# Will this change to a Trainium2 kernel pass its check?

The kernel runs 3 model parts in a row (wan, longf, mobilellm) on the 8 cores of one Trainium2 chip. It is written with Tile and Bass and kept as a source tree under src/, which a build step joins into one file. The check builds it, runs it in the instruction-level simulator with the race detector on, and compares the outputs with a reference. The source before the change passes.

## The change

~~~diff
--- a/src/schedule.py
+++ b/src/schedule.py
@@ -14,14 +14,14 @@
 from src.wan import weights as w_weights
 from src.wan.tokens import own, rows_of
 FIRST, LAST = w_plan.STAGES[0], m_plan.STAGES[-1]
-GROUPS_OF_LOADS = ("load_a", "load_c0", "load_x0", "load_x1", "load_b", "load_c", "load_d", "load_e", "load_f", "load_g", "load_h", "load_i", "load_j", "load_k")
+GROUPS_OF_LOADS = ("load_a", "load_c0", "load_x0", "load_x1", "load_b", "load_c", "load_d", "load_e", "load_f", "load_g", "load_h", "load_i", "load_j", "load_k", "load_l")
 def begin(kit):
     sync, act = (kit.nc.sync, kit.pid_sp), (kit.nc.scalar, kit.pid_act)
     with section(kit, "loads") as s:
         norm.load(kit, s, 0, sync, act)
         mod.load_cond(kit, s, kit.nc.scalar)
         s.prefetch(2, kit.nc.scalar)
-        norm.load(kit, s, 1, sync)
+        norm.load(kit, s, 1, act)
         mod.load_vectors(kit, s, kit.nc.sync)
         consts.load_halves(kit, s, kit.nc.sync)
         w_bias.load(kit, s)
--- a/src/wan/mod.py
+++ b/src/wan/mod.py
@@ -3,7 +3,7 @@
 from src.common.lines import section
 from src.wan import config as C
 def load_cond(kit, s, engine):
-    s.load("load_a", kit.sb["cond_row"], [(kit.sb["cond_row"][:], kit.ins["wan_cond"][:, :])], engine)
+    s.load("load_l", kit.sb["cond_row"], [(kit.sb["cond_row"][:], kit.ins["wan_cond"][:, :])], engine)
 def load_vectors(kit, s, engine):
     sb, ins = kit.sb, kit.ins
     rows, blocks = sb["vec_rows"], lambda x: x.rearrange("(a b) -> a b", b=128)
@@ -31,23 +31,24 @@
     s.dve.did(nc.vector.tensor_copy(rows, psum_out.rearrange("p (a f) -> p a f", a=parts)))
 def add_up(kit, s, rows, psum):
     return s.pe.did(kit.nc.tensor.matmul(psum, lhsT=rows, rhs=kit.sb["halves"][:], start=True, stop=True))
-def vectors(kit, s):
-    nc, sb, (pe, dve, act) = kit.nc, kit.sb, (s.pe, s.dve, s.act)
-    cond, vecs = kit.bank(7)[:, 0:3], kit.bank16(6)[:, 0:93]
+def condition(kit, s):
+    nc, sb, (pe, act), cond = kit.nc, kit.sb, (s.pe, s.act), kit.bank(7)[:, 0:3]
     for k in range(3):
         last = nc.tensor.matmul(cond[:, k:k + 1], lhsT=sb["cond_row"][0:1, k * 128:k * 128 + 128], rhs=sb["ones_sq"][0:1, 0:1], start=True, stop=True)
     act.after(pe, pe.did(last))
     act.did(nc.scalar.activation(sb["cond"][:], cond, ACT.Silu))
     s.finish(act, kit.ps[3])
-    pe.did(nc.tensor.transpose(vecs, sb["vec_rows"][:, :], sb["ident"][0:93, 0:93]))
-    dve.after(pe)
-    dve.did(nc.vector.tensor_copy(sb["vecs"][:], vecs))
-    s.finish(dve, sb["vecs"], kit.ps[3])
-    pe.after(act)
-    s.finish(pe, sb["cond_row"], sb["vec_rows"], sb["ident"], sb["ones_sq"])
+    s.finish(pe, sb["cond_row"], sb["ones_sq"])
+def vectors(kit, s):
+    nc, sb, vecs = kit.nc, kit.sb, kit.bank16(6)[:, 0:93]
+    s.dve.after(s.pe, s.pe.did(nc.tensor.transpose(vecs, sb["vec_rows"][:, :], sb["ident"][0:93, 0:93])))
+    s.dve.did(nc.vector.tensor_copy(sb["vecs"][:], vecs))
+    s.finish(s.dve, sb["vecs"], kit.ps[3])
+    s.finish(s.pe, sb["vec_rows"], sb["ident"])
 def first(kit, s):
     sb = kit.sb
     cols, rows = kit.bank(5)[:, 0:12], kit.bank(4)[0:12, 0:128]
+    s.pe.after(s.act, 1)
     partial(kit, s, ["w_mod_a0", "w_mod_a1"], 2, range(12), cols)
     rows_out(kit, s, sb["mod_a"][:], cols, sb["mod_a_row"][:], rows)
     s.finish(s.dve, sb["mod_a"], sb["mod_a_row"], kit.ps[2])
--- a/src/wan/norm.py
+++ b/src/wan/norm.py
@@ -36,11 +36,12 @@
             def divide(i):
                 dve.after(act, ends[i])
                 normalize(s, tile(kit, i), tile(kit, i), st[i][:, 18:19], st[i][:, 20:21])
-            mod.vectors(kit, s)
+            mod.condition(kit, s)
             nc.scalar.preload_act_table_set(EXP_SET)
             warm(kit, s, 2, 8)
             look(0)
             look(1, 0)
+            mod.vectors(kit, s)
             mod.first(kit, s)
             s.sp.after(dve)
             s.prefetch(2)
@@ -75,7 +76,7 @@
             last = kit.nc.tensor.transpose(self.psum(b, k)[:, a * 128:(a + 1) * 128], tile(kit, 2 * b + a)[:, k * 128:(k + 1) * 128], kit.sb["ident"][:])
         self.turned[b, k] = pe.did(last)
     def modulate(self, b, k):
-        nc, sb, line, p = self.kit.nc, self.kit.sb, self.s.act if k % 5 in (0, 2) else self.s.dve, self.psum(b, k)
+        nc, sb, line, p = self.kit.nc, self.kit.sb, self.s.act if (k % 5 in (0, 2) if b else k < 8) else self.s.dve, self.psum(b, k)
         scale, shift, out = sb["mod"][:, 12 + k:13 + k], sb["mod"][:, k:k + 1], sb[f"h_t{b}"][:, k, :]
         line.after(self.s.pe, self.turned[b, k])
         if line is self.s.dve:
~~~

## Review

No result has been printed yet. The change moves the second token load to the activation queue, gives cond_row its own load semaphore, splits vectors, and reassigns modulate engines. How does src/schedule.py order the loads and what does begin set up?

~~~text
$ cat -n src/schedule.py | sed -n '1,80p'
1	from contextlib import ExitStack
2	from src import landing
3	from src.common import consts
4	from src.common.arena import Arena
5	from src.common.base import BF, POOL, SP, Kit
6	from src.common.exchange import collect, on_rank0
7	from src.common.lines import section
8	from src.common.stream import Stream
9	from src.longf import attend as l_attend, down as l_down, enter as l_enter, output as l_output, plan as l_plan, up as l_up
10	from src.longf import weights as l_weights
11	from src.mobilellm import attend as m_attend, down as m_down, enter as m_enter, output as m_output, plan as m_plan
12	from src.mobilellm import up as m_up, weights as m_weights
13	from src.wan import attention as w_attention, bias as w_bias, cross, cross_output, down, memkv, mod, norm, plan as w_plan, qkv, up
14	from src.wan import weights as w_weights
15	from src.wan.tokens import own, rows_of
16	FIRST, LAST = w_plan.STAGES[0], m_plan.STAGES[-1]
17	GROUPS_OF_LOADS = ("load_a", "load_c0", "load_x0", "load_x1", "load_b", "load_c", "load_d", "load_e", "load_f", "load_g", "load_h", "load_i", "load_j", "load_k")
18	def begin(kit):
19	    sync, act = (kit.nc.sync, kit.pid_sp), (kit.nc.scalar, kit.pid_act)
20	    with section(kit, "loads") as s:
21	        norm.load(kit, s, 0, sync, act)
22	        mod.load_cond(kit, s, kit.nc.scalar)
23	        s.prefetch(2, kit.nc.scalar)
24	        norm.load(kit, s, 1, sync)
25	        mod.load_vectors(kit, s, kit.nc.sync)
26	        consts.load_halves(kit, s, kit.nc.sync)
27	        w_bias.load(kit, s)
28	        w_bias.load_gains(kit, s)
29	def late_loads(kit):
30	    with section(kit, "late loads") as s:
31	        w_bias.load_late(kit, s, kit.nc.sync)
32	        s.load("load_e", kit.sb["x_own"], own(kit.sb["x_own"], kit.ins["wan_x"], kit.pid_sp))
33	def wan_layer(kit, y0):
34	    nc = kit.nc
35	    consts.build(kit)
36	    begin(kit)
37	    norm.measure(kit)
38	    qkv.queries(kit)
39	    qkv.keys(kit)
40	    qkv.values(kit)
41	    late_loads(kit)
42	    w_attention.run(kit)
43	    with memkv.share(kit):
44	        pass
45	    mod.spread(kit)
46	    with section(kit, "cross gain") as s:
47	        w_bias.load_gain(kit, s)
48	    cross.run(kit)
49	    cross_output.run(kit)
50	    with section(kit, "longf loads") as s:
51	        w_bias.load_down(kit, s)
52	        l_enter.load(kit, s, nc.sync)
53	        m_enter.load(kit, s, nc.sync)
54	    up.run(kit)
55	    down.send(kit, 0)
56	    m_enter.load_weights(kit)
57	    l_enter.vectors(kit)
58	    l_enter.row_sums(kit)
59	    l_enter.hand_over(kit, [y0[:, 0:768]], lambda r: [(0, rows_of(y0[:, 0:768], kit.sb["y0_lo"], r))])
60	    m_enter.fold_attention(kit)
61	    down.send(kit, 1)
62	def longf_layer(kit, y0):
63	    l_attend.run(kit)
64	    with m_enter.spread(kit, [y0[:, 768:1536]], lambda r: [(0, rows_of(y0[:, 768:1536], kit.sb["y0_hi"], r))]):
65	        with section(kit, "longf rows") as s:
66	            ready, taken = l_output.run(kit, s)
67	            m_enter.tables(kit, s)
68	            hidden = l_up.run(kit, s, ready, taken)
69	            l_down.run(kit, s, hidden)
70	def mobilellm_layer(kit, y0):
71	    y1 = kit.nc.dram_tensor("y1_whole", list(kit.outs[1].shape), BF)
72	    with collect(kit, [y1[:, :]], lambda r: [(0, l_down.rows_of(kit, y1, r))]):
73	        pass
74	    m_enter.residual(kit)
75	    m_attend.run(kit)
76	    store_whole(kit, 0, y0, range(0, 1024, 512))
77	    m_output.run(kit)
78	    m_up.run(kit)
79	    store_whole(kit, 1, y1, range(0, 640, 320))
80	    m_down.run(kit)
~~~

The lines showed begin loading tokens, cond_row, prefetch, tokens again, then vectors, halves and biases, with fourteen names in GROUPS_OF_LOADS. Which code in src/wan/norm.py loads, measures, turns and modulates, and which waits does it hold?

~~~text
$ cat -n src/wan/norm.py | sed -n '1,80p'
1	from src.common import consts
2	from src.common.base import ACT, ALU, EXP_SET
3	from src.common.lines import section
4	from src.common.norms import moments, normalize, rsqrt, stats
5	from src.common.warm import warm
6	from src.wan import config as C, mod
7	from src.wan.tokens import half
8	def load(kit, s, piece, *queues):
9	    x = kit.sb[f"x_half{piece}"]
10	    for i, (engine, pid) in enumerate(queues):
11	        s.load(f"load_x{piece}", x, half(x, kit.ins["wan_x"], pid % 2, 2 * piece, 2)[i::len(queues)], engine)
12	def load_rope(kit, s, engine, pid):
13	    for name in ("cos", "sin"):
14	        s.load("load_d", kit.sb[name], half(kit.sb[name], kit.ins[f"wan_{name}"], pid % 2, 0, 4), engine)
15	def tile(kit, i):
16	    return kit.sb[f"x_half{i // 2}"][:, i % 2, :]
17	def measure(kit):
18	    nc, sb = kit.nc, kit.sb
19	    with mod.spread_first(kit):
20	        with section(kit, "wan modulation a, norm") as s:
21	            act, dve = s.act, s.dve
22	            st = [sb["ln_stat"][:, 21 * i:21 * i + 21] for i in range(C.TILES)]
23	            ends = {}
24	            def look(i, other=None):
25	                for c in range(3):
26	                    stats(s, tile(kit, i), st[i], c, 3)
27	                    if c == 0 and other is not None:
28	                        mean, rstd = st[other][:, 18:19], st[other][:, 20:21]
29	                        dve.after(act, ends[other])
30	                        act.after(dve, dve.did(nc.vector.tensor_scalar(out=mean, in0=mean, scalar1=rstd, scalar2=-1.0, op0=ALU.mult, op1=ALU.mult)))
31	                        act.did(nc.scalar.activation(tile(kit, other), tile(kit, other), ACT.Identity, scale=rstd, bias=mean))
32	                moments(s, st[i], 3)
33	                act.after(dve)
34	                rsqrt(s, st[i][:, 20:21], st[i][:, 19:20], "eps6")
35	                ends[i] = act.n
36	            def divide(i):
37	                dve.after(act, ends[i])
38	                normalize(s, tile(kit, i), tile(kit, i), st[i][:, 18:19], st[i][:, 20:21])
39	            mod.vectors(kit, s)
40	            nc.scalar.preload_act_table_set(EXP_SET)
41	            warm(kit, s, 2, 8)
42	            look(0)
43	            look(1, 0)
44	            mod.first(kit, s)
45	            s.sp.after(dve)
46	            s.prefetch(2)
47	            load_rope(kit, s, nc.sync, kit.pid_sp)
48	            s.load("load_b", sb["mem"], [(sb["mem"][:], kit.ins["wan_mem"][:, :])])
49	            consts.load_pick(kit, s, nc.sync, kit.pid_sp)
50	            look(2, 1)
51	            s.finish(act, sb["x_half0"])
52	            look(3)
53	            divide(2)
54	            divide(3)
55	            s.finish(dve, sb["x_half1"])
56	            s.finish(act, sb["ln_stat"], sb["eps6"])
57	            s.finish(s.pe, sb["heat"], kit.ps[1])
58	class Turned:
59	    def __init__(self, kit, s):
60	        self.kit, self.s, self.turned, self.emptied = kit, s, {}, {}
61	    def begin(self):
62	        kit, s = self.kit, self.s
63	        warm(kit, s, 4, 14)
64	        ready = mod.apply_first(kit, s, kit.bank(7)[:, 0:24])
65	        s.act.after(s.dve, ready)
66	        s.dve.after(s.dve, ready)
67	        s.refill(s.dve, ready, "w_cq1")
68	    def psum(self, b, k):
69	        return self.kit.bank16(4 * b + k % 4)[:, 0:256]
70	    def turn(self, b, k):
71	        kit, pe = self.kit, self.s.pe
72	        if k >= 4:
73	            pe.after(*self.emptied[b, k - 4])
74	        for a in range(2):
75	            last = kit.nc.tensor.transpose(self.psum(b, k)[:, a * 128:(a + 1) * 128], tile(kit, 2 * b + a)[:, k * 128:(k + 1) * 128], kit.sb["ident"][:])
76	        self.turned[b, k] = pe.did(last)
77	    def modulate(self, b, k):
78	        nc, sb, line, p = self.kit.nc, self.kit.sb, self.s.act if k % 5 in (0, 2) else self.s.dve, self.psum(b, k)
79	        scale, shift, out = sb["mod"][:, 12 + k:13 + k], sb["mod"][:, k:k + 1], sb[f"h_t{b}"][:, k, :]
80	        line.after(self.s.pe, self.turned[b, k])
~~~

The lines of src/schedule.py gave the order of the loads but not the bodies of mod. What do the functions of src/wan/mod.py wait for, which banks do they use, and which tiles do they finish?

~~~text
$ cat -n src/wan/mod.py | sed -n '1,80p'
1	from src.common.base import ACT, ALU, BF
2	from src.common.exchange import gather
3	from src.common.lines import section
4	from src.wan import config as C
5	def load_cond(kit, s, engine):
6	    s.load("load_a", kit.sb["cond_row"], [(kit.sb["cond_row"][:], kit.ins["wan_cond"][:, :])], engine)
7	def load_vectors(kit, s, engine):
8	    sb, ins = kit.sb, kit.ins
9	    rows, blocks = sb["vec_rows"], lambda x: x.rearrange("(a b) -> a b", b=128)
10	    s.load("load_a", rows, [
11	        (rows[0:72, :], blocks(ins["wan_b_mod"][:])), (rows[72:89, :], blocks(ins["wan_b_up"][0:2176])),
12	        (rows[89:90, :], blocks(ins["wan_b_up"][2112:2240])), (rows[90:93, :], blocks(ins["wan_b_v"][:])),
13	    ], engine)
14	def partial(kit, s, names, per, blocks, psum, last_of_all=True):
15	    views = [s.weights(n) for n in names]
16	    for b in blocks:
17	        for k in range(3):
18	            w = views[k // per][:, k % per, b * 128:b * 128 + 128]
19	            last = kit.nc.tensor.matmul(psum[:, b:b + 1], lhsT=w, rhs=kit.sb["cond"][:, k:k + 1], start=k == 0, stop=k == 2)
20	    s.pe.did(last)
21	    for n in names if last_of_all else ():
22	        s.drop(n, hold=True)
23	def rows_out(kit, s, cols, psum, rows, psum_out):
24	    nc, parts = kit.nc, rows.shape[1]
25	    s.dve.after(s.pe)
26	    s.dve.did(nc.vector.tensor_copy(cols, psum))
27	    s.pe.after(s.dve)
28	    for i in range(parts):
29	        last = nc.tensor.transpose(psum_out[:, 128 * i:128 * i + 128], cols[:, 12 * i:12 * i + 12], kit.sb["ident_f"][:])
30	    s.dve.after(s.pe, s.pe.did(last))
31	    s.dve.did(nc.vector.tensor_copy(rows, psum_out.rearrange("p (a f) -> p a f", a=parts)))
32	def add_up(kit, s, rows, psum):
33	    return s.pe.did(kit.nc.tensor.matmul(psum, lhsT=rows, rhs=kit.sb["halves"][:], start=True, stop=True))
34	def vectors(kit, s):
35	    nc, sb, (pe, dve, act) = kit.nc, kit.sb, (s.pe, s.dve, s.act)
36	    cond, vecs = kit.bank(7)[:, 0:3], kit.bank16(6)[:, 0:93]
37	    for k in range(3):
38	        last = nc.tensor.matmul(cond[:, k:k + 1], lhsT=sb["cond_row"][0:1, k * 128:k * 128 + 128], rhs=sb["ones_sq"][0:1, 0:1], start=True, stop=True)
39	    act.after(pe, pe.did(last))
40	    act.did(nc.scalar.activation(sb["cond"][:], cond, ACT.Silu))
41	    s.finish(act, kit.ps[3])
42	    pe.did(nc.tensor.transpose(vecs, sb["vec_rows"][:, :], sb["ident"][0:93, 0:93]))
43	    dve.after(pe)
44	    dve.did(nc.vector.tensor_copy(sb["vecs"][:], vecs))
45	    s.finish(dve, sb["vecs"], kit.ps[3])
46	    pe.after(act)
47	    s.finish(pe, sb["cond_row"], sb["vec_rows"], sb["ident"], sb["ones_sq"])
48	def first(kit, s):
49	    sb = kit.sb
50	    cols, rows = kit.bank(5)[:, 0:12], kit.bank(4)[0:12, 0:128]
51	    partial(kit, s, ["w_mod_a0", "w_mod_a1"], 2, range(12), cols)
52	    rows_out(kit, s, sb["mod_a"][:], cols, sb["mod_a_row"][:], rows)
53	    s.finish(s.dve, sb["mod_a"], sb["mod_a_row"], kit.ps[2])
54	    s.finish(s.pe, sb["cond"], sb["ident_f"])
55	def rows(kit, name):
56	    flat = lambda x: x[:].rearrange("p a f -> p (a f)")
57	    return flat(kit.sb[f"{name}_rows"]), flat(kit.sb[f"{name}_row"])
58	def spread_first(kit):
59	    return gather(kit, [rows(kit, "mod_a")], "R p f -> S (R p) f")
60	def apply_first(kit, s, psum):
61	    nc, sb = kit.nc, kit.sb
62	    add_up(kit, s, sb["mod_a_rows"][:, 0, :], psum)
63	    s.dve.after(s.pe)
64	    s.dve.did(nc.vector.tensor_tensor(out=sb["mod"][:, 0:24], in0=psum, in1=sb["vecs"][:, 0:24], op=ALU.add))
65	    s.dve.after(s.dve)
66	    return s.dve.did(nc.vector.tensor_scalar(out=sb["mod"][:, 12:24], in0=sb["mod"][:, 12:24], scalar1=1.0, scalar2=None, op0=ALU.add))
67	def second(kit, s, cols, half):
68	    partial(kit, s, ["w_mod_b0", "w_mod_b1", "w_mod_b2"], 1, range(12 * half, 12 * half + 12), cols, half == 1)
69	def second_out(kit, s, cols, psum):
70	    sb = kit.sb
71	    rows_out(kit, s, sb["mod_b"][:], cols, sb["mod_b_row"][:], psum)
72	    s.finish(s.dve, sb["mod_b"], sb["mod_b_row"], kit.ps[2], kit.ps[3])
73	    s.finish(s.pe, sb["cond"], sb["ident_f"])
74	def sums(kit, s):
75	    nc, sb, psum = kit.nc, kit.sb, kit.bank(6)[:, 0:48]
76	    for i in range(2):
77	        add_up(kit, s, sb["mod_b_rows"][:, i, :], psum[:, 24 * i:24 * i + 24])
78	    s.dve.after(s.pe)
79	    order = lambda x, names: x.rearrange(f"p ({names} b) -> p t i b", t=2, i=2)
80	    n = s.dve.did(nc.vector.tensor_tensor(
~~~

The lines of src/schedule.py use section from src/common/lines.py for several groups of loads. How do load, did, after, finish and prefetch count and wait there?

~~~text
$ cat -n src/common/lines.py | sed -n '1,80p'
1	from contextlib import contextmanager
2	class Line:
3	    def __init__(self, engine, sem):
4	        self.engine, self.sem, self.n = engine, sem, 0
5	    def did(self, inst, by=1):
6	        inst.then_inc(self.sem, by)
7	        self.n += by
8	        return self.n
9	    def after(self, line, n=None):
10	        self.engine.wait_ge(line.sem, line.n if n is None else n)
11	class Section:
12	    def __init__(self, kit):
13	        nc, sem = kit.nc, kit.sems
14	        self.kit, self.done, self.loaded, self.read, self.groups, self.touched, self.recent = kit, {}, {}, {}, {}, {}, []
15	        self.pe, self.dve, self.act = Line(nc.tensor, sem["pe"]), Line(nc.vector, sem["dve"]), Line(nc.scalar, sem["act"])
16	        self.pool, self.sp = Line(nc.gpsimd, sem["pool"]), Line(nc.sync, sem["sp"])
17	    def finish(self, line, *tensors, n=None):
18	        self.done.setdefault((line.sem, line.n if n is None else n), []).extend(t[:] for t in tensors)
19	    def claim(self, line, *tensors):
20	        line.engine.clobber_nop([line.engine.lower_ap(t[:]) for t in tensors])
21	    def touch(self, line, *banks):
22	        for bank in banks:
23	            self.touched[line.sem, bank // 2] = line.n
24	    def load(self, group, tensor, parts, engine=None, reads=()):
25	        engine = engine or self.kit.nc.sync
26	        sem = self.kit.sems[group]
27	        entry = self.groups.setdefault(group, [sem, 0, []])
28	        for dst, src in parts:
29	            engine.dma_start(out=dst, in_=src).then_inc(sem, 16)
30	            entry[1] += 16
31	        entry[2] += [tensor, *reads]
32	    def weights(self, name, line=None):
33	        stream = self.kit.stream
34	        slot = stream.slot(name)
35	        if slot in self.loaded:
36	            (line or self.pe).engine.wait_ge(stream.sems[slot], self.loaded[slot])
37	        return stream.get(name)
38	    def drop(self, name, line=None, n=None, hold=False):
39	        stream, line = self.kit.stream, line or self.pe
40	        self.read[stream.slot(name)] = (line, line.n if n is None else n)
41	        stream.release(name)
42	        if not hold:
43	            self.refill()
44	    def release(self, name):
45	        self.kit.stream.release(name)
46	    def refill(self, line=None, n=None, upto=None, pace=None):
47	        stream = self.kit.stream
48	        if line:
49	            self.sp.after(line, n)
50	        while (slot := stream.free(upto)) is not None:
51	            if slot in self.read:
52	                self.sp.after(*self.read[slot])
53	            if pace and len(self.recent) >= pace:
54	                self.sp.engine.wait_ge(*self.recent[-pace])
55	            self.loaded[slot] = stream.issue(self.loaded.get(slot, 0))
56	            self.recent.append((stream.sems[slot], self.loaded[slot]))
57	    def prefetch(self, count, engine=None):
58	        stream = self.kit.stream
59	        for _ in range(count):
60	            slot = stream.free(None)
61	            self.loaded[slot] = stream.issue(engine=engine)
62	    def keep(self, *names, line=None):
63	        stream, line = self.kit.stream, line or self.pe
64	        for name in names:
65	            self.read[stream.slot(name)] = (line, line.n)
66	    def close(self):
67	        stream = self.kit.stream
68	        for slot, (line, n) in self.read.items():
69	            if slot not in self.loaded:
70	                self.finish(line, stream.slots[slot], n=n)
71	        for (sem, pair), n in self.touched.items():
72	            self.done.setdefault((sem, n), []).append(self.kit.ps[pair][:])
73	        for line in (self.pe, self.dve, self.act, self.pool, self.sp):
74	            if line.n:
75	                self.done.setdefault((line.sem, line.n), [])
76	        for sem, n, tensors in self.groups.values():
77	            self.done.setdefault((sem, n), []).extend(t[:] for t in tensors)
78	        for slot, n in self.loaded.items():
79	            self.done.setdefault((stream.sems[slot], n), []).append(stream.slots[slot][:])
80	@contextmanager
~~~

The lines showed that after waits for the count it is given, or else for the line's current count, and that load counts 16 for each part into a group semaphore. Hazards so far: look(0) with activation against the split vectors, bank sharing in modulate, and the new semaphore load_l. How does section open and close?

~~~text
$ cat -n src/common/lines.py | sed -n '80,150p'
80	@contextmanager
81	def section(kit, name):
82	    s = Section(kit)
83	    with kit.tc.tile_critical(name=name, done=s.done):
84	        yield s
85	        s.close()
~~~

The lines of src/wan/norm.py showed modulate choosing an engine by k and waiting on turned, with the rest of its body beyond line 80. What do emptied, the second wait and the finish of Turned look like?

~~~text
$ cat -n src/wan/norm.py | sed -n '77,130p'
77	    def modulate(self, b, k):
78	        nc, sb, line, p = self.kit.nc, self.kit.sb, self.s.act if k % 5 in (0, 2) else self.s.dve, self.psum(b, k)
79	        scale, shift, out = sb["mod"][:, 12 + k:13 + k], sb["mod"][:, k:k + 1], sb[f"h_t{b}"][:, k, :]
80	        line.after(self.s.pe, self.turned[b, k])
81	        if line is self.s.dve:
82	            n = line.did(nc.vector.tensor_scalar(out=out, in0=p, scalar1=scale, scalar2=shift, op0=ALU.mult, op1=ALU.add))
83	        else:
84	            n = line.did(nc.scalar.activation(out, p, ACT.Identity, scale=scale, bias=shift))
85	        self.emptied[b, k] = (line, n)
86	        self.s.touch(line, 4 * b + k % 4)
87	    def run(self, b, ahead, step):
88	        for k in range(C.KT + ahead):
89	            if k < C.KT:
90	                self.turn(b, k)
91	                step()
92	            if k >= ahead:
93	                self.modulate(b, k - ahead)
94	    def wait(self, b):
95	        for line in (self.s.act, self.s.dve):
96	            self.s.pe.after(line, max(n for (tiles, _), (by, n) in self.emptied.items() if tiles == b and by is line))
97	    def finish(self):
98	        s, sb = self.s, self.kit.sb
99	        s.finish(s.pe, sb["x_half0"], sb["x_half1"], sb["ident"], sb["halves"], sb["mod_a_rows"], sb["heat"])
100	        s.finish(s.dve, sb["mod"], sb["vecs"], sb["h_t0"], sb["h_t1"])
101	        s.finish(s.act, sb["h_t0"], sb["h_t1"])
102	def rope_tables(kit, s):
103	    nc, sb = kit.nc, kit.sb
104	    for a in range(2):
105	        s.dve.did(nc.vector.tensor_copy(sb["cos2"][:, :, :, a], sb["cos"][:]))
106	        s.dve.did(nc.vector.tensor_scalar(out=sb["sin2"][:, :, :, a], in0=sb["sin"][:], scalar1=-1.0 if a == 0 else 1.0, scalar2=None, op0=ALU.mult))
107	    s.finish(s.dve, sb["cos"], sb["sin"])
~~~

The lines of src/wan/norm.py showed wait(b) waiting for the highest count of both lines. The lines of src/schedule.py import src/wan/plan.py. At which stages do its tiles begin and end, since look(0) now precedes the transpose of vec_rows?

~~~text
$ cat -n src/wan/plan.py | sed -n '1,60p'
1	from src.common.base import BF, F32
2	from src.wan.config import D, G, H, HALF, HEADS, HT, KT, TILES
3	STAGES = ["w_mod", "w_ln", "w_q", "w_qkv", "w_attn", "w_mix", "w_o", "w_cq", "w_cross", "w_co", "w_up", "w_down", "w_out"]
4	BUFFERS = [
5	    ("cond_row", [1, 384], BF, "w_mod", "w_mod"), ("cond", [128, 3], BF, "w_mod", "w_attn"),
6	    ("vec_rows", [93, 128], BF, "w_mod", "w_mod"), ("vecs", [128, 93], F32, "w_mod", "w_up"),
7	    ("mod_a", [128, 12], F32, "w_mod", "w_mod"), ("mod_a_row", [12, 1, 128], F32, "w_mod", "w_q"), ("mod_a_rows", [96, 1, 128], F32, "w_mod", "w_q"),
8	    ("mod_b", [128, 24], F32, "w_qkv", "w_qkv"), ("mod_b_row", [12, 2, 128], F32, "w_qkv", "w_attn"), ("mod_b_rows", [96, 2, 128], F32, "w_qkv", "w_attn"),
9	    ("gate_rows", [12, 2, 128], BF, "w_qkv", "w_attn"),
10	    ("mod", [128, 72], F32, "w_mod", "w_co"),
11	    ("mem", [128, D], BF, "w_mod", "w_qkv"), ("mem_t", [128, KT, 128], BF, "w_qkv", "w_qkv"),
12	    ("mk", [128, G], BF, "w_qkv", "w_qkv"), ("memkv", [128, 6, 128], BF, "w_qkv", "w_o"),
13	    ("memkv_all", [128, 8, 6, 128], BF, "w_qkv", "w_cross"),
14	    ("brow", [128, D], BF, "w_attn", "w_cq"), ("brow_g", [128, 768], BF, "w_mod", "w_qkv"),
15	    ("g_q", [128, G], BF, "w_mod", "w_qkv"), ("g_k", [128, G], BF, "w_mod", "w_qkv"), ("g_ck", [128, G], BF, "w_mod", "w_qkv"),
16	    ("g_cq", [128, D], BF, "w_attn", "w_cq"),
17	    *((f"x_half{j}", [128, 2, D], BF, "w_mod", "w_q") for j in range(2)), ("ln_stat", [128, 84], F32, "w_ln", "w_ln"), *((f"h_t{b}", [128, KT, 256], BF, "w_q", "w_qkv") for b in range(2)),
18	    ("cos", [128, TILES, 64], BF, "w_mod", "w_q"), ("sin", [128, TILES, 64], BF, "w_mod", "w_q"),
19	    ("cos2", [128, TILES, 64, 2], BF, "w_q", "w_qkv"), ("sin2", [128, TILES, 64, 2], BF, "w_q", "w_qkv"),
20	    ("raw", [128, 2, G], BF, "w_q", "w_qkv"), ("rope_a", [128, 2, G], BF, "w_q", "w_qkv"), ("rope_b", [128, 2, G], BF, "w_q", "w_qkv"),
21	    ("rot", [128, 2, TILES, G], BF, "w_q", "w_qkv"), ("square", [128, 512], BF, "w_q", "w_cq"),
22	    ("ssq", [128, 9], F32, "w_q", "w_qkv"), ("sum_row", [9, 128], F32, "w_qkv", "w_qkv"), ("sum_rows", [72, 128], F32, "w_qkv", "w_qkv"),
23	    ("rstd", [128, 9], F32, "w_qkv", "w_qkv"), ("stat", [128, 64], F32, "w_o", "w_co"),
24	    ("diag8", [128, 8, 128], BF, "w_qkv", "w_qkv"), ("diag4", [128, 4, 128], BF, "w_o", "w_cross"), ("diag_m", [128, 128], BF, "w_qkv", "w_qkv"),
25	    *((f"k_{o}{h}", [128, 512], BF, "w_qkv", "w_attn") for h in range(HEADS) for o in ("own", "oth")),
26	    ("v_own", [128, TILES, G], BF, "w_qkv", "w_attn"), ("v_oth", [128, TILES, G], BF, "w_qkv", "w_attn"),
27	    *((f"q_t{h}", [128, 512], BF, "w_qkv", "w_attn") for h in range(HEADS)),
28	    ("prob_wide", [128, 3, 1024], BF, "w_attn", "w_attn"), ("prob_t_wide", [128, 3, 1024], BF, "w_attn", "w_attn"),
29	    ("diag", [128, 3, 2, 128], BF, "w_attn", "m_attn"), ("att_stat", [128, 24], F32, "w_attn", "m_attn"),
30	    *((f"mix{h}", [128, 8, 64], BF, "w_attn", "w_mix") for h in range(3)), *((f"mix_all{h}", [128, 8, 64], BF, "w_attn", "w_o") for h in range(3)),
31	    ("x_own", [128, D], BF, "w_attn", "w_o"), ("gate2", [128, D], BF, "w_attn", "w_o"), ("gate5", [128, D], BF, "w_attn", "l_o"),
32	    ("x1", [128, D], F32, "w_o", "w_up"), ("b_co", [128, D], BF, "w_attn", "w_o"), ("b_down", [128, D], BF, "w_up", "w_up"), ("x1_b", [128, D], BF, "w_o", "w_o"), *((f"x1_t{c}", [128, 4, 128], BF, "w_o", "w_cq") for c in range(3)),
33	    ("q2", [128, D], BF, "w_o", "w_cq"), *((f"q2_t{c}", [128, 4, 128], BF, "w_o", "w_cross") for c in range(3)), ("cq", [128, 4], F32, "w_o", "w_cross"),
34	    ("p2", [128, H, 256], BF, "w_o", "w_cross"), ("p2_t", [128, 2 * H, 128], BF, "w_o", "w_cross"),
35	    *((f"cmix{c}", [128, 4, 128], BF, "w_o", "w_co") for c in range(3)), ("x2", [128, D], F32, "w_co", "l_o"),
36	    ("x2_h", [128, D], BF, "w_co", "w_co"), *((f"h2{o}{c}", [128, 4, 128], BF, "w_co", "w_up") for c in range(3) for o in ("", "_oth")),
37	    ("hid", [128, HT, 256], BF, "w_up", "l_o"), ("x2g", [128, 384], F32, "w_down", "l_o"),
38	    *((f"part{i}{o}", [128, HALF], BF, "w_down", "l_o") for i in range(2) for o in ("", "_oth")),
39	    *((f"y0_{h}", [128, HALF], BF, "w_down", "l_down") for h in ("lo", "hi")),
40	]
~~~

The lines of src/wan/plan.py name stages as strings, and schedule.py imports Arena from src/common/arena.py. How does that file turn stages into offsets and which lines let two tiles share bytes?

~~~text
$ grep -rnE . src/common/arena.py
1:from src.common.base import BF, F32, U8, nbytes
2:ARENA_BYTES = 206 * 1024
3:RING_SLOTS, SLOT_BYTES = 20, 6144
4:PAD = 64
5:FAR = 5
6:def round_up(n):
7:    return (n + PAD - 1) // PAD * PAD
8:def plan(rows, stages, base):
9:    for far in range(FAR, 0, -1):
10:        out = place(rows, stages, base, far)
11:        if not isinstance(out, str):
12:            return out
13:    raise AssertionError(out)
14:def place(rows, stages, base, far):
15:    at = {s: i for i, s in enumerate(stages)}
16:    size_of = lambda r: round_up(nbytes(r[1], r[2]))
17:    life = lambda r: at[r[4]] - at[r[3]] + 1
18:    todo = sorted(rows, key=lambda r: (life(r) < len(stages), -life(r) * size_of(r), r[0]))
19:    placed, out = [], {}
20:    for name, shape, dtype, first, last in todo:
21:        lo, hi, size = at[first], at[last], round_up(nbytes(shape, dtype))
22:        assert lo <= hi and name not in out, name
23:        best = None
24:        for offset in sorted({0, *(o + s for o, s, _, _ in placed), *(o - size for o, _, _, _ in placed)}):
25:            if offset < 0 or offset + size > base:
26:                continue
27:            gap = far
28:            for o, s, a, b in placed:
29:                if o < offset + size and offset < o + s:
30:                    gap = min(gap, a - hi if a > hi else lo - b)
31:            if gap > 0 and (best is None or gap > best[0]):
32:                best = (gap, offset)
33:        if not best:
34:            return f"{name}: no {size} bytes at {first}..{last}"
35:        placed.append((best[1], size, lo, hi))
36:        out[name] = (best[1], shape, dtype)
37:    return out
38:class Arena:
39:    def __init__(self, ctx, nc, rows, groups, stages):
40:        region = ctx.enter_context(nc.sbuf_tensor("arena", [128, ARENA_BYTES], U8))
(58 lines in all)
~~~

Line 31 of src/common/arena.py keeps the offset with the largest gap. The lines of src/wan/norm.py import the statistics from src/common/norms.py. Do stats and moments of look(0) wait for the tensor engine, and which engine writes ln_stat first?

~~~text
$ cat -n src/common/norms.py | sed -n '1,30p'
1	from src.common.base import ACT, ALU
2	def rsqrt(s, out, x, eps, scale=1.0):
3	    act = s.act
4	    act.did(act.engine.activation(out, x, ACT.Ln, bias=s.kit.sb[eps][0:x.shape[0], :], scale=scale))
5	    act.after(act)
6	    return act.did(act.engine.activation(out, out, ACT.Exp, scale=-0.5))
7	def rsqrt_once(s, out, x, eps, scale=1.0):
8	    return s.act.did(s.act.engine.activation(out, x, ACT.Abs_reciprocal_sqrt, bias=s.kit.sb[eps][0:x.shape[0], :], scale=scale))
9	def stats(s, x, st, c, chunks):
10	    n = x.shape[1] // chunks
11	    return s.dve.did(s.dve.engine.bn_stats(out=st[:, 6 * c:6 * c + 6], in_=x[:, c * n:(c + 1) * n]))
12	def moments(s, st, chunks):
13	    s.dve.after(s.dve)
14	    end = 6 * chunks
15	    return s.dve.did(s.dve.engine.bn_aggr(out=st[:, end:end + 2], in_=st[:, 0:end].rearrange("p (c s) -> p c s", s=6)))
16	def normalize(s, out, x, mean, rstd):
17	    return s.dve.did(s.dve.engine.tensor_scalar(out=out, in0=x, scalar1=mean, scalar2=rstd, op0=ALU.subtract, op1=ALU.mult))
~~~

Lines 9 to 15 of src/common/norms.py showed bn_stats, on the vector engine, writing ln_stat with no wait for the tensor engine. By plan.py and arena.py, ln_stat likely lies on cond_row when far is 1. What do the docs say about ordering inside a tile_critical body?

~~~text
$ grep -rnE 'tile_critical.*(order|wait|inside|body|sync)|inside a critical|critical body|(does not|no) (order|sync).*critical' docs
(library or docs, not printed)
~~~

The lines of src/wan/norm.py import warm from src/common/warm.py, and warm stands between the condition and look(0). Does it increment a count of the tensor engine or make another engine wait for it?

~~~text
$ cat -n src/common/warm.py | sed -n '1,12p'
1	def warm(kit, s, bank, count):
2	    for _ in range(count):
3	        kit.nc.tensor.matmul(kit.bank(bank), lhsT=kit.sb["ident"][:], rhs=kit.sb["heat"][:], start=True, stop=True)
~~~

Warm holds matmuls without counts. The grep of the docs pointed to docs/trainium-docs/programming-models/02-tile.md, where line 118 says that Tile adds no waits between the instructions of a section's body. How does that page treat waits between the instructions of one body?

~~~text
$ cat -n docs/trainium-docs/programming-models/02-tile.md | sed -n '116,176p'
(library or docs, not printed)
~~~

Line 118 of that page showed that Tile puts no waits of its own between the instructions of one body, so it does not order bn_stats after the matmuls of the same section. The placement likely puts ln_stat on cond_row when far is 1, and the split moved the vector engine's wait behind look(0) and look(1, 0).

## Verdict

1. The change puts x_half1 on the activation queue, gives cond_row the semaphore load_l, delays the vec_rows transpose until after look(0) and look(1, 0), and gives activation k < 8 of b = 0.
2. Loads: load() counts each part, and done lists both groups. Closed.
3. mod.first: pe.after(act, 1) follows the Silu, the first activation increment. Closed.
4. modulate: turn waits for emptied[b, k - 4]; wait(b) takes both lines' highest counts. Closed.
5. Memory: cond_row lives in w_mod, ln_stat in w_ln (plan.py lines 5, 17), so arena.py may overlap them. When far is 1, which is first fit, cond_row (768 bytes) and ln_stat (336, rounded to 384) likely start at the same offset.
6. Before, dve.after(pe) in vectors (mod.py line 43) followed the cond_row matmuls and preceded bn_stats of look(0). Now that wait comes after both looks. stats has no wait for the tensor engine, and warm has none.
7. Tile adds no waits between the instructions of one section's body, and both accesses stand in the same body. The bn_stats write to ln_stat is therefore unordered with the matmuls' read of cond_row. This weighs most: data race. The offsets remain likely, since no output prints them.

Forecast: data race.

## The check

~~~text
tile_stack_wan_longf_mobilellm.py: 49 modules, 2643 lines
E   concourse.bass_interp.WorkerRaceCondition: Worker process crashed during simulation: 1 (exit code 1), 2 (exit code 1), 3 (exit code 1), 4 (exit code 1), 5 (exit code 1), 6 (exit code 1), 7 (exit code 1), 8 (exit code 1)
E   Worker 1 raised bass_rust.RaceCondition: Single-core race (core 0)
E   WRITE(timed_kernel/ln_stat_287) without proper synchronization with prior op READ(timed_kernel/cond_row_279) which is PE instruction #1, but this WRITE is only synchronized with PE instructions through #0.
E   Prior Instruction I-378 :  PE Matmult wait:S[dve]>=6 out=[dt.float32@ps3_set+512:[[1024, 128], [1, 1]]] in=[dt.bfloat16@timed_kernel/ones_sq_143_set:[[128, 1], [1, 1]], dt.bfloat16@timed_kernel/cond_row_279_set:[[384, 1], [1, 128]]] start_tensor_calc=True stop_tensor_calc=True tile_size=(32, 128) tile_position=(0, 0)  layer=timed_kernel
E   Current Instruction I-392 : DVE BNStats wait:S[dve]>=8 out=[dt.float32@timed_kernel/ln_stat_287_set:[[84, 128], [1, 6]]] in=[dt.bfloat16@timed_kernel/x_half0_158_set:[[3072, 128], [1, 512]]]  update:S[dve]++1 layer=timed_kernel
E   Prior READ AP: PhysicalAccessPattern(ap=[[384, 1], [1, 128]], offset=0, dtype=dt.bfloat16, dynamic_ap_info=None, memref='timed_kernel/cond_row_279', memsetref='timed_kernel/cond_row_279_set', shape_register=None, bass_ap=None)
E   Current WRITE AP: PhysicalAccessPattern(ap=[[84, 128], [1, 6]], offset=0, dtype=dt.float32, dynamic_ap_info=None, memref='timed_kernel/ln_stat_287', memsetref='timed_kernel/ln_stat_287_set', shape_register=None, bass_ap=None)
E   Shadow view of prior READ:27
E   Shadow view of current WRITE:35
E   Prior Instruction Traceback:
E     File "test_sim_stack_wan_longf_mobilellm.py", line 1161, in test_tile_stack_wan_longf_mobilellm
E       _rtest()
E     File "test_sim_stack_wan_longf_mobilellm.py", line 867, in test_tile_stack_wan_longf_mobilellm
E       _ret = tile_stack_wan_longf_mobilellm_kernel(tc, ins, outs)
E     File "src/main.py:7, in tile_stack_wan_longf_mobilellm_kernel
E       schedule__run(tc, ins, outs)
E     File "src/schedule.py:99, in schedule__run
E       schedule__wan_layer(kit, y0)
E     File "src/schedule.py:37, in schedule__wan_layer
E       wan_norm__measure(kit)
E     File "src/wan/norm.py:39, in wan_norm__measure
E       wan_mod__condition(kit, s)
E     File "src/wan/mod.py:37, in wan_mod__condition
E       last = nc.tensor.matmul(cond[:, k:k + 1], lhsT=sb["cond_row"][0:1, k * 128:k * 128 + 128], rhs=sb["ones_sq"][0:1, 0:1], start=True, stop=True)
E   Current Instruction Traceback:
E     File "test_sim_stack_wan_longf_mobilellm.py", line 1161, in test_tile_stack_wan_longf_mobilellm
E       _rtest()
E     File "test_sim_stack_wan_longf_mobilellm.py", line 867, in test_tile_stack_wan_longf_mobilellm
E       _ret = tile_stack_wan_longf_mobilellm_kernel(tc, ins, outs)
E     File "src/main.py:7, in tile_stack_wan_longf_mobilellm_kernel
E       schedule__run(tc, ins, outs)
E     File "src/schedule.py:99, in schedule__run
E       schedule__wan_layer(kit, y0)
E     File "src/schedule.py:37, in schedule__wan_layer
E       wan_norm__measure(kit)
E     File "src/wan/norm.py:42, in wan_norm__measure
E       look(0)
E     File "src/wan/norm.py:26, in look
E       common_norms__stats(s, wan_norm__tile(kit, i), st[i], c, 3)
E     File "src/common/norms.py:11, in common_norms__stats
E       return s.dve.did(s.dve.engine.bn_stats(out=st[:, 6 * c:6 * c + 6], in_=x[:, c * n:(c + 1) * n]))
E   caused by RuntimeError: in instruction I-392: OpDebugInfo(OpDebugInfoData { op_name: None, tensorizer_id: None, filename: Some("tile_stack_wan_longf_mobilellm.py"), lineno: Some(694), bass_funcname: Some("common_norms__stats"), kernel_name: Some("test_tile_stack_wan_longf_mobilellm:timed_kernel"), 
E   (The other workers' errors are in this exception's `raised`, and on stderr.)
1 failed
~~~

## Finding the cause

The check reported the race: bn_stats of look(0) writes ln_stat while the first matmul of condition may still read cond_row, as tensor instruction 1 lies past what the vector engine had synchronized. Which lines does the changed src/wan/mod.py hold around condition and vectors?

~~~text
$ cat -n src/wan/mod.py | sed -n '30,58p'
30	    s.dve.after(s.pe, s.pe.did(last))
31	    s.dve.did(nc.vector.tensor_copy(rows, psum_out.rearrange("p (a f) -> p a f", a=parts)))
32	def add_up(kit, s, rows, psum):
33	    return s.pe.did(kit.nc.tensor.matmul(psum, lhsT=rows, rhs=kit.sb["halves"][:], start=True, stop=True))
34	def condition(kit, s):
35	    nc, sb, (pe, act), cond = kit.nc, kit.sb, (s.pe, s.act), kit.bank(7)[:, 0:3]
36	    for k in range(3):
37	        last = nc.tensor.matmul(cond[:, k:k + 1], lhsT=sb["cond_row"][0:1, k * 128:k * 128 + 128], rhs=sb["ones_sq"][0:1, 0:1], start=True, stop=True)
38	    act.after(pe, pe.did(last))
39	    act.did(nc.scalar.activation(sb["cond"][:], cond, ACT.Silu))
40	    s.finish(act, kit.ps[3])
41	    s.finish(pe, sb["cond_row"], sb["ones_sq"])
42	def vectors(kit, s):
43	    nc, sb, vecs = kit.nc, kit.sb, kit.bank16(6)[:, 0:93]
44	    s.dve.after(s.pe, s.pe.did(nc.tensor.transpose(vecs, sb["vec_rows"][:, :], sb["ident"][0:93, 0:93])))
45	    s.dve.did(nc.vector.tensor_copy(sb["vecs"][:], vecs))
46	    s.finish(s.dve, sb["vecs"], kit.ps[3])
47	    s.finish(s.pe, sb["vec_rows"], sb["ident"])
48	def first(kit, s):
49	    sb = kit.sb
50	    cols, rows = kit.bank(5)[:, 0:12], kit.bank(4)[0:12, 0:128]
51	    s.pe.after(s.act, 1)
52	    partial(kit, s, ["w_mod_a0", "w_mod_a1"], 2, range(12), cols)
53	    rows_out(kit, s, sb["mod_a"][:], cols, sb["mod_a_row"][:], rows)
54	    s.finish(s.dve, sb["mod_a"], sb["mod_a_row"], kit.ps[2])
55	    s.finish(s.pe, sb["cond"], sb["ident_f"])
56	def rows(kit, name):
57	    flat = lambda x: x[:].rearrange("p a f -> p (a f)")
58	    return flat(kit.sb[f"{name}_rows"]), flat(kit.sb[f"{name}_row"])
~~~

Lines 34 to 41 of src/wan/mod.py showed that the vector engine has no wait in condition, while the activation engine waits for the last matmul there. A wait of the vector engine at the same count would order bn_stats after the reads of cond_row. Does the check pass with this wait added?

The message names a write of ln_stat by bn_stats (src/common/norms.py line 11, from look(0) at src/wan/norm.py line 42) against a read of cond_row by a matmul of condition (src/wan/mod.py line 37). The two tiles share bytes, because src/wan/plan.py gives cond_row to w_mod and ln_stat to w_ln, and src/common/arena.py allows that. Tile adds no waits between instructions of a section's body. Before the change, dve.after(pe) in vectors stood ahead of look(0) and ordered the write. The change moved that wait with the vec_rows transpose behind look(1, 0) and left condition with a wait of the activation engine alone, so the vector engine could write while the matmuls still read.

~~~diff
--- a/src/wan/mod.py
+++ b/src/wan/mod.py
@@ -36,6 +36,7 @@
     for k in range(3):
         last = nc.tensor.matmul(cond[:, k:k + 1], lhsT=sb["cond_row"][0:1, k * 128:k * 128 + 128], rhs=sb["ones_sq"][0:1, 0:1], start=True, stop=True)
     act.after(pe, pe.did(last))
+    s.dve.after(pe)
     act.did(nc.scalar.activation(sb["cond"][:], cond, ACT.Silu))
     s.finish(act, kit.ps[3])
     s.finish(pe, sb["cond_row"], sb["ones_sq"])
~~~

The vector engine will wait for count 1 of the tensor engine, reached at the last cond_row matmul, before look(0). The late transpose of vec_rows and its copy stay after look(1, 0). The check likely passes; the remaining doubt is whether ln_stat also shares bytes with vec_rows.

~~~text
tile_stack_wan_longf_mobilellm.py: 49 modules, 2644 lines
Relative error of output 0 in the simulator: 2.553e-03
Relative error of output 1 in the simulator: 5.171e-03
Relative error of output 2 in the simulator: 6.190e-03
1 passed
~~~

## Why

In src/wan/plan.py, cond_row lives in stage w_mod and ln_stat in w_ln, so src/common/arena.py may give both the same bytes; the RaceCondition, which sets a write of ln_stat against a read of cond_row, shows that they share some. The old vectors in src/wan/mod.py held dve.after(pe) behind the cond_row matmuls and ahead of look(0) in src/wan/norm.py. The change moved that wait behind look(1, 0), so bn_stats of look(0) was not ordered after the matmuls in condition. With s.dve.after(pe) added in condition and the rest of the change kept, the check passed. In these runs, the write of ln_stat raced with the read of cond_row where no vector-engine wait covering those matmuls stood ahead of look(0), and the versions with such a wait there passed.

Read before the verdict: src/schedule.py:1-80, src/wan/norm.py:1-80, src/wan/mod.py:1-80, src/common/lines.py:1-80, src/common/lines.py:80-150, src/wan/norm.py:77-130, src/wan/plan.py:1-60, src/common/norms.py:1-30, src/common/warm.py:1-12, docs/trainium-docs/programming-models/02-tile.md:116-176.
